# Will this change to a Trainium2 kernel pass its check?

The kernel runs 3 model parts in a row (pythia1b, helium, granmoe) on the 8 cores of one Trainium2 chip. It is written with Tile and Bass and kept as a source tree under src/, which a build step joins into one file. The check builds it, runs it in the instruction-level simulator with the race detector on, and compares the outputs with a reference. The source before the change passes.

## The change

~~~diff
--- a/src/common/arena.py
+++ b/src/common/arena.py
@@ -1,7 +1,7 @@
 from concourse import mybir
 from src.common.names import BF, F32
 REGIONS = {
-    "const": 2720,
+    "const": 2816,
     "late": 12288,
     "small": 12288,
     "mlp": 73728,
--- a/src/common/kernel.py
+++ b/src/common/kernel.py
@@ -1,3 +1,4 @@
+from src.common import setup
 from src.common.arena import Arena
 from src.common.banks import Banks
 from src.common.order import Count
@@ -9,9 +10,12 @@
         self.banks = Banks(tc.nc)
         self.pe, self.act, self.dve, self.pool = (Count(tc, n) for n in ("pe", "act", "dve", "pool"))
         self.stream = Stream(self)
-        self.counts = [self.pe, self.act, self.dve, self.pool, *self.stream.lanes]
+        self.small = [Count(tc, f"small{i}") for i in range(2)]
+        self.counts = [self.pe, self.act, self.dve, self.pool, *self.small, *self.stream.lanes]
         self.mark = {}
         self.section = None
+    def col(self, name, i):
+        return setup.column(self, name, i)
     def use(self, constant):
         if self.section is not None:
             self.section.constants[constant.name] = constant
--- a/src/common/setup.py
+++ b/src/common/setup.py
@@ -1,19 +1,27 @@
 from src.common import constants
 from src.common.names import BF, F32, P
-from src.common.vectors import Vectors
-def consts(k):
-    nc, place = k.nc, k.arena.place
+from src.common.vectors import FIRST, SECOND, Vectors
+def place(k):
+    place = k.arena.place
     k.ident = place("const", 0, "ident", [P, P], BF, (0, 10))
     k.ones = place("const", 256, "ones", [P, P], BF, (0, 10))
     k.mask = place("const", 512, "mask", [96, 192], BF, (0, 3))
     k.swap = place("const", 896, "swap", [64, 64], BF, (0, 2))
-    k.half = place("const", 1792, "minus_half", [P, 2], F32, (0, 10))
-    k.eps = place("const", 2272, "eps", [P, 1], F32, (0, 10))
+    k.eps = place("const", 2272, "eps", [P, 2], F32, (0, 10))
+    k.vectors = [Vectors(k, 1024, FIRST, "a"), Vectors(k, 2304, SECOND, "b")]
+def early(k):
+    nc = k.nc
     constants.identity(nc, k.ident[:])
-    nc.vector.memset(k.half[:], -0.5)
-    nc.vector.memset(k.eps[:], 1e-6)
+    nc.vector.memset(k.eps[:, 0:1], 1e-6)
+    nc.vector.memset(k.eps[:, 1:2], 1e-5)
     nc.vector.memset(k.ones[:], 1.0)
     constants.swap_matrix(nc, k.swap[:], 32)
     constants.causal_mask(nc, k.mask[:], 96)
-    k.vec = Vectors(k)
+def column(k, name, i):
+    v = k.vectors[0] if name in k.vectors[0].first else k.vectors[1]
+    at = v.first[name] + i
+    return k.use(v.cols)[:, at:at + 1]
+def columns(k, name, n):
+    v = k.vectors[0] if name in k.vectors[0].first else k.vectors[1]
+    return k.use(v.cols)[:, v.first[name]:v.first[name] + n]
 
--- a/src/common/stream.py
+++ b/src/common/stream.py
@@ -14,6 +14,10 @@
         self.last[i] = self.lanes[i].up(queue.dma_start(out=dst, in_=src), by=16)
         s.frees(self.last[i], tensor)
         return self.last[i]
+    def batch(self, s, count, loads, queue):
+        for _, dst, src in loads:
+            mark = count.up(queue.dma_start(out=dst, in_=src), by=16)
+        s.frees(mark, *(tensor for tensor, _, _ in loads))
     def run(self, s, loads):
         for tensor, dst, src in loads:
             self.load(s, tensor, dst, src)
--- a/src/common/vectors.py
+++ b/src/common/vectors.py
@@ -1,27 +1,28 @@
+from src.common import evacuate, transpose
 from src.common.names import BF, F32, P
-VECTORS = [("pythia1b_g_a", 16), ("pythia1b_b_a", 16), ("pythia1b_g_m", 16), ("pythia1b_b_m", 16), ("pythia1b_b_q", 2),
-           ("pythia1b_b_k", 2), ("pythia1b_b_v", 2), ("pythia1b_b_up", 8), ("pythia1b_b_o", 2), ("pythia1b_b_down", 2),
-           ("helium_g_m", 16), ("granmoe_g_a", 8)]
+FIRST = [("pythia1b_g_a", 16), ("pythia1b_b_a", 16), ("pythia1b_g_m", 16), ("pythia1b_b_m", 16)]
+SECOND = [("pythia1b_b_q", 2), ("pythia1b_b_k", 2), ("pythia1b_b_v", 2), ("pythia1b_b_up", 8), ("pythia1b_b_o", 2),
+          ("pythia1b_b_down", 2), ("helium_g_m", 16), ("granmoe_g_a", 8)]
 class Vectors:
-    def __init__(self, k):
-        self.k = k
+    def __init__(self, k, at, names, set_name):
         place = k.arena.place
-        self.rows = place("const", 1536, "rows", [P, P], BF, (0, 1))
-        self.cols = place("const", 1024, "cols", [P, P], F32, (0, 10))
-        self.first, at = {}, 0
-        for name, n in VECTORS:
-            self.first[name] = at
-            at += n
-    def load(self, k, queues):
-        k.nc.vector.memset(self.rows[:], 0.0)
-        for i, (name, n) in enumerate(VECTORS):
-            at = self.first[name]
-            queues[i % len(queues)].dma_start(out=self.rows[at:at + n, :], in_=k.ins[name][:].rearrange("(k p) -> k p", p=P))
-    def turn(self, k):
-        bank = k.banks.plain()
-        k.nc.tensor.transpose(bank.b[:, 0:P], self.rows[:], k.ident[:])
-        k.nc.vector.tensor_copy(out=self.cols[:], in_=bank.b[:, 0:P])
-    def col(self, name, i):
-        at = self.first[name] + i
-        return self.k.use(self.cols)[:, at:at + 1]
+        self.k, self.names = k, names
+        self.count = sum(n for _, n in names)
+        self.rows = place("const", at, "rows_" + set_name, [self.count, P], BF, (0, 1))
+        self.cols = place("const", at + 256, "cols_" + set_name, [P, self.count], F32, (0, 10))
+        self.first, row = {}, 0
+        for name, n in names:
+            self.first[name] = row
+            row += n
+    def loads(self):
+        rows = lambda name, n: self.rows[self.first[name]:self.first[name] + n, :]
+        return [(self.rows, rows(name, n), self.k.ins[name][:].rearrange("(k p) -> k p", p=P)) for name, n in self.names]
+    def turn(self, s):
+        k, n = self.k, self.count
+        bank = k.banks.next(s)
+        done = transpose.into(k, bank, [(bank.b[:, 0:n], self.rows[:])], n)
+        there = evacuate.copy(k, k.nc.vector, bank, done, self.cols[:], bank.b[:, 0:n])
+        s.frees(done, self.rows)
+        s.frees(there, self.cols)
+        return there
 
--- a/src/granmoe/load.py
+++ b/src/granmoe/load.py
@@ -2,6 +2,9 @@
 from src.granmoe.config import K, TILES
 def tiles(ap):
     return ap.rearrange("(k p) n -> p k n", p=P)
+def angles(k):
+    t = k.gr.angles
+    return [(t, t[:, i, :], k.ins[name][0:1, :].to_broadcast([P, 32])) for i, name in enumerate(("granmoe_cos", "granmoe_sin"))]
 def projections(k):
     p = k.gr
     return [(p.w_q, p.w_q[:], tiles(k.ins["granmoe_w_q"][:, :])),
--- a/src/granmoe/norm.py
+++ b/src/granmoe/norm.py
@@ -1,4 +1,4 @@
-from src.common import fold, rms
+from src.common import fold, rms, setup
 from src.common.names import ACT, ALU
 from src.common.order import wait
 from src.granmoe.config import EPS, K, ROWS
@@ -17,8 +17,7 @@
     bank.free = there = k.dve.up(nc.vector.tensor_copy(out=p.y1[:], in_=out))
     wait(nc.scalar, there)
     squared = k.act.up(nc.scalar.activation(out=p.sq[:], in_=p.y1[:], func=ACT.Square))
-    first = k.vec.first["granmoe_g_a"]
-    gain = k.use(k.vec.cols)[:, first:first + K].unsqueeze(2).to_broadcast([128, K, ROWS])
+    gain = setup.columns(k, "granmoe_g_a", K).unsqueeze(2).to_broadcast([128, K, ROWS])
     h = k.dve.up(nc.vector.tensor_tensor(out=p.h[:], in0=p.y1[:], in1=gain, op=ALU.mult), after=there)
     bank = k.banks.next(s)
     summed = rms.add_squares(k, bank.f[:, 0:ROWS], [p.sq[:, c, :] for c in range(K)], True, True, bank.free, squared)
--- a/src/granmoe/plan.py
+++ b/src/granmoe/plan.py
@@ -6,9 +6,9 @@
         self.w_q = a("tail", 0, "g_w_q", [P, K, P], BF, (0, 9))
         self.w_kv = a("tail", 2048, "g_w_kv", [P, K, P], BF, (0, 9))
         self.rot = a("tail", 4096, "g_rot", [P, 3, P], BF, (0, 9))
-        self.sel = a("att", 9984, "g_sel", [P, 2, P], BF, (0, 0))
-        self.swp = a("att", 10496, "g_swp", [P, 2, P], BF, (0, 0))
-        self.angles = a("att", 11008, "g_angles", [P, 2, 32], BF, (0, 0))
+        self.sel = a("att", 9984, "g_sel", [P, 2, P], BF, (0, 1))
+        self.swp = a("att", 10496, "g_swp", [P, 2, P], BF, (0, 1))
+        self.angles = a("att", 11008, "g_angles", [P, 2, 32], BF, (0, 1))
         self.w_o = a("mlp", 36864, "g_w_o", [P, 2, 1024], BF, (7, 9))
         self.keys = [a("hm", 3072 * j, f"g_keys{j}", [P, 24, 64], BF, (7, 8)) for j in range(3)]
         self.v = [a("att", 5376 + 3072 * j, f"g_v{j}", [P, 24, 64], BF, (5, 9)) for j in range(3)]
--- a/src/helium/norm.py
+++ b/src/helium/norm.py
@@ -6,7 +6,7 @@
     nc, p, marks = k.nc, k.he, []
     for j in range(2):
         for r in range(8):
-            marks.append(k.dve.up(nc.vector.tensor_scalar_mul(p.h[j][:, r, :], k.py.y[j][:, r, :], k.vec.col("helium_g_m", 2 * r + j))))
+            marks.append(k.dve.up(nc.vector.tensor_scalar_mul(p.h[j][:, r, :], k.py.y[j][:, r, :], k.col("helium_g_m", 2 * r + j))))
         s.frees(marks[-1], k.py.y[j])
     return marks
 def squares(k, s):
--- a/src/pythia1b/load.py
+++ b/src/pythia1b/load.py
@@ -1,23 +1,25 @@
 from concourse import bass
 from src.common.names import P
 from src.pythia1b.config import K
-def rows(k):
-    nc, p, x = k.nc, k.py, k.ins["pythia1b_x"]
-    for i, queue in ((0, nc.scalar), (1, nc.sync), (2, nc.scalar)):
-        queue.dma_start(out=p.x[i][:], in_=x[i * P:(i + 1) * P, :])
-def tables(k):
-    nc, p = k.nc, k.py
-    for t, name in zip(p.angles, ("pythia1b_cos", "pythia1b_sin")):
-        for h in range(2):
-            nc.scalar.dma_start(out=t[:, :, 32 * h:32 * h + 32], in_=k.ins[name][:, :].rearrange("(t p) n -> p t n", p=P))
-    nc.sync.dma_start(out=p.xc[:], in_=k.ins["pythia1b_x"][:, bass.ds(k.core * 256, 256)].rearrange("(t p) n -> p t n", p=P))
+def rows(k, s):
+    p, x = k.py, k.ins["pythia1b_x"]
+    for i in range(3):
+        for h, queue in enumerate((k.nc.scalar, k.nc.sync)):
+            cols = slice(1024 * h, 1024 * h + 1024)
+            k.stream.load(s, p.x[i], p.x[i][:, cols], x[i * P:(i + 1) * P, cols], queue)
+def angles(k):
+    names = zip(k.py.angles, ("pythia1b_cos", "pythia1b_sin"))
+    return [(t, t[:, :, 32 * h:32 * h + 32], k.ins[name][:, :].rearrange("(t p) n -> p t n", p=P)) for t, name in names for h in range(2)]
+def residual(k):
+    src = k.ins["pythia1b_x"][:, bass.ds(k.nc.sync.partition_id() * 256, 256)]
+    k.nc.sync.dma_start(out=k.py.xc[:], in_=src.rearrange("(t p) n -> p t n", p=P))
 def weights(k):
     p = k.py
     w = lambda n: k.ins["pythia1b_" + n]
     tiles = lambda ap: ap.rearrange("(k p) n -> p k n", p=P)
     loads = []
     for t, n in ((p.w_k, "w_k"), (p.w_q, "w_q"), (p.w_v, "w_v")):
-        loads += [(t, t[:, c:c + 4, :], tiles(w(n)[P * c:P * (c + 4), :])) for c in range(0, K, 4)]
+        loads += [(t, t[:, c:c + 8, :], tiles(w(n)[P * c:P * (c + 8), :])) for c in range(0, K, 8)]
     loads += [(t, t[:], tiles(w("w_up")[512 * i:512 * i + 512, :])) for i, t in enumerate(p.w_up)]
     loads += [(p.w_o, p.w_o[:], tiles(w("w_o")[:, :]))]
     loads += [(t, t[:], tiles(w("w_down")[256 * i:256 * i + 256, :])) for i, t in enumerate(p.w_down)]
--- a/src/pythia1b/mix.py
+++ b/src/pythia1b/mix.py
@@ -26,7 +26,7 @@
         bank = k.banks.next(s)
         pairs = [(p.v[0:n, j, m * P:(m + 1) * P], p.pt[half][0:n, j, :]) for j, n in key_tiles(half)]
         done = matmul.group(k, bank, bank.f[:, 0:HALF], pairs, k.mark["pt", half])
-        there = evacuate.add_column(k, nc.vector, bank, done, p.mix[half][:, m, :], bank.f[:, 0:HALF], k.vec.col("pythia1b_b_v", m))
+        there = evacuate.add_column(k, nc.vector, bank, done, p.mix[half][:, m, :], bank.f[:, 0:HALF], k.col("pythia1b_b_v", m))
     k.mark["mix", half] = there
     s.frees(there, p.mix[half])
     s.frees(done, p.v, p.pt[half])
--- a/src/pythia1b/norm.py
+++ b/src/pythia1b/norm.py
@@ -1,42 +1,54 @@
 from src.common import evacuate, transpose
 from src.common.names import ACT, ALU, P
 from src.common.order import Section, wait
-from src.pythia1b.config import EPS
-def statistics(k, i):
+def chunk(k, i, c):
+    k.mark["stats"] = k.dve.up(k.nc.vector.bn_stats(out=k.py.stats[:, i, c, :], in_=k.py.x[i][:, 512 * c:512 * c + 512]))
+def root(k, i):
     nc, p = k.nc, k.py
-    mv = lambda c: p.mv[:, i, c:c + 1]
-    for c in range(4):
-        m = k.dve.up(nc.vector.bn_stats(out=p.stats[:, i, c, :], in_=p.x[i][:, 512 * c:512 * c + 512]))
-    m = k.dve.up(nc.vector.bn_aggr(out=p.mv[:, i, 0:2], in_=p.stats[:, i]), after=m)
-    wait(nc.gpsimd, m)
-    m = k.pool.up(nc.gpsimd.tensor_scalar_add(mv(3), mv(1), EPS))
-    m = k.pool.up(nc.gpsimd.tensor_tensor(out=mv(2), in0=mv(3), in1=k.use(k.half)[:, 0:1], op=ALU.pow), after=m)
+    m = k.dve.up(nc.vector.bn_aggr(out=p.mv[:, i, 0:2], in_=p.stats[:, i]), after=k.mark["stats"])
+    wait(nc.scalar, m)
+    return k.act.up(nc.scalar.activation(out=p.mv[:, i, 2:3], in_=p.mv[:, i, 1:2], func=ACT.Sqrt, bias=k.use(k.eps)[:, 1:2], scale=1.0))
+def factors(k, i, m):
+    nc, p = k.nc, k.py
+    wait(nc.vector, m)
+    m = k.dve.up(nc.vector.reciprocal(out=p.mv[:, i, 3:4], in_=p.mv[:, i, 2:3]))
     if i == 2:
         return m
-    m = k.pool.up(nc.gpsimd.tensor_tensor(out=mv(4), in0=mv(0), in1=mv(2), op=ALU.mult), after=m)
-    return k.pool.up(nc.gpsimd.tensor_scalar_mul(mv(4), mv(4), -1.0), after=m)
+    return k.dve.up(nc.vector.scalar_tensor_tensor(out=p.mv[:, i, 4:5], in0=p.mv[:, i, 0:1], scalar=-1.0, in1=p.mv[:, i, 3:4], op0=ALU.mult, op1=ALU.mult), after=m)
+def scale_on_act(k, i, m):
+    nc, p = k.nc, k.py
+    wait(nc.scalar, m)
+    return k.act.up(nc.scalar.activation(out=p.x[i][:], in_=p.x[i][:], func=ACT.Identity, bias=p.mv[:, i, 4:5], scale=p.mv[:, i, 3:4]))
+def turn(k, s, i, h, m, reader):
+    nc, p = k.nc, k.py
+    bank = k.banks.next(s)
+    pairs = [(bank.b[:, c * P:(c + 1) * P], p.x[i][:, (8 * h + c) * P:(8 * h + c + 1) * P]) for c in range(8)]
+    done = transpose.into(k, bank, pairs, P, m)
+    evacuate.copy(k, reader, bank, done, p.xt[:, 8 * h:8 * h + 8, i * P:(i + 1) * P], bank.b.rearrange("p (c t) -> p c t", c=8))
+    s.frees(bank.free, p.xt)
+    s.frees(done, p.x[i])
 def emit(k):
     nc, p = k.nc, k.py
+    act, dve = nc.scalar, nc.vector
     with Section(k) as s:
+        for c in range(4):
+            chunk(k, 0, c)
+        roots = [root(k, 0)]
         scaled = []
-        for i in range(3):
-            m = statistics(k, i)
-            if i < 2:
-                wait(nc.scalar, m)
-                scaled.append(k.act.up(nc.scalar.activation(out=p.x[i][:], in_=p.x[i][:], func=ACT.Identity, bias=p.mv[:, i, 4:5], scale=p.mv[:, i, 2:3])))
-            else:
-                wait(nc.vector, m)
-                scaled.append(k.dve.up(nc.vector.tensor_scalar(out=p.x[i][:], in0=p.x[i][:], scalar1=p.mv[:, i, 0:1], scalar2=p.mv[:, i, 2:3], op0=ALU.subtract, op1=ALU.mult)))
-        readers = [nc.scalar, nc.scalar, nc.scalar, nc.vector, nc.vector, nc.scalar]
-        for i in range(3):
-            for h in range(2):
-                bank = k.banks.next(s)
-                pairs = [(bank.b[:, c * P:(c + 1) * P], p.x[i][:, (8 * h + c) * P:(8 * h + c + 1) * P]) for c in range(8)]
-                turned = transpose.into(k, bank, pairs, P, scaled[i])
-                evacuate.copy(k, readers[2 * i + h], bank, turned, p.xt[:, 8 * h:8 * h + 8, i * P:(i + 1) * P], bank.b.rearrange("p (c t) -> p c t", c=8))
-                s.frees(bank.free, p.xt)
-            s.frees(turned, p.x[i])
-        s.frees(scaled[2], p.stats)
+        for i in (1, 2):
+            for c in range(4):
+                chunk(k, i, c)
+                if c == 1:
+                    scaled.append(scale_on_act(k, i - 1, factors(k, i - 1, roots[-1])))
+            roots.append(root(k, i))
+            turn(k, s, i - 1, 0, scaled[i - 1], act)
+            if i == 2:
+                m = factors(k, 2, roots[2])
+                halves = [k.dve.up(dve.tensor_scalar(out=p.x[2][:, 1024 * h:1024 * h + 1024], in0=p.x[2][:, 1024 * h:1024 * h + 1024],
+                                                     scalar1=p.mv[:, 2, 0:1], scalar2=p.mv[:, 2, 3:4], op0=ALU.subtract, op1=ALU.mult), after=m) for h in range(2)]
+            turn(k, s, i - 1, 1, scaled[i - 1], (act, dve)[i - 1])
+        turn(k, s, 2, 0, halves[0], dve)
+        turn(k, s, 2, 1, halves[1], act)
+        s.frees(halves[1], p.stats, p.mv)
         s.frees(scaled[1], p.mv)
-        s.frees(scaled[2], p.mv)
 
--- a/src/pythia1b/plan.py
+++ b/src/pythia1b/plan.py
@@ -13,12 +13,12 @@
         self.w_o = a("mlp", 0, "w_o", [P, 2, 2048], BF, (0, 9))
         self.w_up = [a("mlp", 8192 * (1 + i), f"w_up{i}", [P, 4, 1024], BF, (0, 6)) for i in range(4)]
         self.w_down = [a("mlp", 8192 * (5 + i), f"w_down{i}", [P, 2, 2048], BF, (0, 9)) for i in range(4)]
-        self.stats = a("const", 1824, "stats", [P, 3, 4, 6], F32, (1, 1))
-        self.mv = a("const", 2112, "mv", [P, 3, 5], F32, (1, 1))
-        self.soft = a("const", 2176, "soft", [Q, 4, 4], F32, (3, 4))
-        self.bias = a("const", 2240, "bias_od", [P, 2], F32, (0, 10))
-        self.xc = a("att", 0, "xc", [P, 3, 256], BF, (0, 0))
-        self.angles = [a("att", 1536 + 384 * i, f"angles{i}", [P, 3, 64], BF, (0, 0)) for i in range(2)]
+        self.stats = a("att", 5376, "stats", [P, 3, 4, 6], F32, (1, 1))
+        self.mv = a("att", 5664, "mv", [P, 3, 5], F32, (1, 1))
+        self.soft = a("const", 1536, "soft", [Q, 4, 4], F32, (3, 4))
+        self.bias = a("const", 1600, "bias_od", [P, 2], F32, (0, 10))
+        self.xc = a("att", 0, "xc", [P, 3, 256], BF, (0, 3))
+        self.angles = [a("att", 1536 + 384 * i, f"angles{i}", [P, 3, 64], BF, (0, 1)) for i in range(2)]
         self.xct = a("att", 2304, "xct", [P, 2, ROWS], BF, (0, 10))
         self.cos = a("att", 3840, "cos", [64, ROWS], BF, (0, 2))
         self.sin = a("att", 4608, "sin", [64, ROWS], BF, (0, 2))
--- a/src/pythia1b/project.py
+++ b/src/pythia1b/project.py
@@ -1,11 +1,11 @@
 from src.common import evacuate, matmul
 from src.common.names import ALU, P
 from src.common.order import Section, wait
-from src.pythia1b import rotary
+from src.pythia1b import rotary, tables
 from src.pythia1b.config import K, ROWS, SCALE
 def affine(k, out, gain, bias, c):
     nc, p = k.nc, k.py
-    return k.dve.up(nc.vector.tensor_scalar(out=out[:, c, :], in0=p.xt[:, c, :], scalar1=k.vec.col(gain, c), scalar2=k.vec.col(bias, c), op0=ALU.mult, op1=ALU.add))
+    return k.dve.up(nc.vector.tensor_scalar(out=out[:, c, :], in0=p.xt[:, c, :], scalar1=k.col(gain, c), scalar2=k.col(bias, c), op0=ALU.mult, op1=ALU.add))
 def side(k, s, name, m, marks=None):
     nc, p = k.nc, k.py
     w, out = (p.w_k, p.k) if name == "k" else (p.w_q, p.q)
@@ -15,7 +15,7 @@
         wait(nc.tensor, marks and marks[c])
         inst = nc.tensor.matmul(bank.f[:, 0:ROWS], lhsT=w[:, c, m * P:(m + 1) * P], rhs=p.ha[:, c, :], start=c == 0, stop=c == K - 1)
     done = k.pe.up(inst)
-    column = k.vec.col("pythia1b_b_" + name, m)
+    column = k.col("pythia1b_b_" + name, m)
     if name == "k":
         evacuate.add_column(k, nc.scalar, bank, done, out[:, m, :], bank.f[:, 0:ROWS], column)
     else:
@@ -30,11 +30,14 @@
 def emit(k):
     p = k.py
     with Section(k) as s:
+        wait(k.nc.vector, k.vectors[0].turn(s))
         ready = [affine(k, p.ha, "pythia1b_g_a", "pythia1b_b_a", c) for c in range(K)]
         for c in range(K):
             hm = affine(k, p.hm, "pythia1b_g_m", "pythia1b_b_m", c)
         _, k0 = side(k, s, "k", 0, ready)
         done_k, k1 = side(k, s, "k", 1)
+        k.vectors[1].turn(s)
+        tables.angles(k, s)
         _, q0 = side(k, s, "q", 0)
         turned_k = rotary.turn(k, s, p.k, k0)
         done_q, q1 = side(k, s, "q", 1)
--- a/src/pythia1b/tables.py
+++ b/src/pythia1b/tables.py
@@ -1,17 +1,25 @@
-from src.common.names import P
+from src.common import evacuate, transpose
+from src.common.names import ALU, P
 from src.pythia1b.config import ROWS
-def emit(k):
+def angles(k, s):
+    p = k.py
+    for table, t in zip(p.angles, (p.cos, p.sin)):
+        bank = k.banks.next(s)
+        pairs = [(bank.b[0:64, i * P:(i + 1) * P], table[:, i, :]) for i in range(3)]
+        done = transpose.into(k, bank, pairs, P)
+        there = evacuate.copy(k, k.nc.vector, bank, done, t[:], bank.b[0:64, 0:ROWS])
+        s.frees(done, table)
+        s.frees(there, t)
+    return there
+def residual(k, s):
     nc, p = k.nc, k.py
     for j in range(2):
-        bank = k.banks.plain()
-        for i in range(3):
-            nc.tensor.transpose(bank.b[:, i * P:(i + 1) * P], p.xc[:, i, j * P:(j + 1) * P], k.ident[:])
-        nc.vector.tensor_copy(out=p.xct[:, j, :], in_=bank.b[:, 0:ROWS])
-    for table, t in zip(p.angles, (p.cos, p.sin)):
-        bank = k.banks.plain()
-        for i in range(3):
-            nc.tensor.transpose(bank.b[0:64, i * P:(i + 1) * P], table[:, i, :], k.ident[:])
-        nc.vector.tensor_copy(out=t[:], in_=bank.b[0:64, 0:ROWS])
-    for j in range(2):
-        nc.vector.tensor_add(out=p.bias[:, j:j + 1], in0=k.vec.col("pythia1b_b_o", j), in1=k.vec.col("pythia1b_b_down", j))
+        bank = k.banks.next(s)
+        pairs = [(bank.b[:, i * P:(i + 1) * P], p.xc[:, i, j * P:(j + 1) * P]) for i in range(3)]
+        done = transpose.into(k, bank, pairs, P)
+        there = evacuate.copy(k, nc.vector, bank, done, p.xct[:, j, :], bank.b[:, 0:ROWS])
+        s.frees(done, p.xc)
+        s.frees(there, p.xct)
+        there = k.dve.up(nc.vector.tensor_tensor(out=p.bias[:, j:j + 1], in0=k.col("pythia1b_b_o", j), in1=k.col("pythia1b_b_down", j), op=ALU.add))
+        s.frees(there, p.bias)
 
--- a/src/pythia1b/up.py
+++ b/src/pythia1b/up.py
@@ -8,7 +8,7 @@
     pairs = [(p.w_up[c // 4][:, c % 4, f * P:(f + 1) * P], p.hm[:, c, columns(half)]) for c in range(K)]
     done = matmul.group(k, bank, bank.f[:, 0:HALF], pairs)
     wait(nc.scalar, done)
-    bank.free = k.act.up(nc.scalar.activation(out=p.hid[half][f][:], in_=bank.f[:, 0:HALF], func=ACT.Gelu_apprx_tanh, bias=k.vec.col("pythia1b_b_up", f), scale=1.0))
+    bank.free = k.act.up(nc.scalar.activation(out=p.hid[half][f][:], in_=bank.f[:, 0:HALF], func=ACT.Gelu_apprx_tanh, bias=k.col("pythia1b_b_up", f), scale=1.0))
     k.mark["hid", half, f] = bank.free
     s.frees(bank.free, p.hid[half][f])
     s.frees(done, p.hm, *p.w_up)
--- a/src/schedule.py
+++ b/src/schedule.py
@@ -13,7 +13,7 @@
 EVEN, ODD = range(0, 16, 2), range(1, 16, 2)
 def run(tc, ins, outs):
     k = Kernel(tc, ins, outs)
-    k.core = k.nc.partition_id()
+    setup.place(k)
     k.py, k.he, k.gr = PythiaPlan(k), HeliumPlan(k), GranmoePlan(k)
     targets = [*k.py.recv[LATE], *k.py.recv[EARLY], *k.py.y, k.he.recv, k.he.last_recv, k.gr.recv, *k.py.dram, k.he.dram]
     with tc.manual_schedule():
@@ -27,25 +27,25 @@
         k.x.close()
     k.arena.close()
 def first_rows(k):
-    load.rows(k)
-    setup.consts(k)
-    k.vec.load(k, [k.nc.scalar, k.nc.sync])
-    load.tables(k)
-    k.nc.scalar.dma_start(out=k.gr.angles[:, 0, :], in_=k.ins["granmoe_cos"][0:1, :].to_broadcast([128, 32]))
-    k.nc.scalar.dma_start(out=k.gr.angles[:, 1, :], in_=k.ins["granmoe_sin"][0:1, :].to_broadcast([128, 32]))
+    weights = load.weights(k)
     with Section(k) as s:
-        k.stream.run(s, load.weights(k))
+        load.rows(k, s)
+        k.stream.batch(s, k.small[0], k.vectors[0].loads(), k.nc.scalar)
+        k.stream.run(s, weights[:2])
+        k.stream.batch(s, k.small[1], k.vectors[1].loads() + load.angles(k) + granmoe_load.angles(k), k.nc.sync)
+        k.stream.run(s, weights[2:])
         k.stream.run(s, granmoe_load.projections(k))
-    k.vec.turn(k)
-    tables.emit(k)
+    load.residual(k)
+    setup.early(k)
+    norm.emit(k)
     rotation.emit(k)
-    norm.emit(k)
     project.emit(k)
 def attention_and_late_rows(k):
     p = k.py
     with Section(k) as s:
         k.stream.run(s, helium_load.gate_up(k))
         scores.emit(k, s)
+        tables.residual(k, s)
         up.tiles(k, s, LATE, (0, 1))
         mix.turn(k, s, LATE)
         up.tiles(k, s, LATE, (2,))
~~~

## Review

The diff reorders first_rows in src/schedule.py: loads but for the xc load now go through k.stream and k.small inside a Section, and norm.emit precedes rotation.emit. What stands in src/schedule.py before and after first_rows, including the sections and the manual_schedule block that the hunk names?

~~~text
$ cat -n src/schedule.py | sed -n '1,80p'
1	from src.common import rows, setup
2	from src.common.exchange import Exchange
3	from src.common.kernel import Kernel
4	from src.common.order import Section
5	from src.granmoe import keys, load as granmoe_load, mix as granmoe_mix, norm as granmoe_norm, output, project as granmoe_project
6	from src.granmoe import rotation, scores as granmoe_scores
7	from src.granmoe.plan import Plan as GranmoePlan
8	from src.helium import down as helium_down, fold as helium_fold, gate, load as helium_load, norm as helium_norm
9	from src.helium.plan import Plan as HeliumPlan
10	from src.pythia1b import down, fold, load, mix, norm, project, scores, tables, up
11	from src.pythia1b.config import EARLY, LATE
12	from src.pythia1b.plan import Plan as PythiaPlan
13	EVEN, ODD = range(0, 16, 2), range(1, 16, 2)
14	def run(tc, ins, outs):
15	    k = Kernel(tc, ins, outs)
16	    k.core = k.nc.partition_id()
17	    k.py, k.he, k.gr = PythiaPlan(k), HeliumPlan(k), GranmoePlan(k)
18	    targets = [*k.py.recv[LATE], *k.py.recv[EARLY], *k.py.y, k.he.recv, k.he.last_recv, k.gr.recv, *k.py.dram, k.he.dram]
19	    with tc.manual_schedule():
20	        k.x = Exchange(k, [t[:] if len(t.shape) < 3 or t not in (*k.py.dram, k.he.dram) else t[:, :, :] for t in targets], 14)
21	        first_rows(k)
22	        attention_and_late_rows(k)
23	        late_exchange(k)
24	        helium(k)
25	        granmoe(k)
26	        ends(k)
27	        k.x.close()
28	    k.arena.close()
29	def first_rows(k):
30	    load.rows(k)
31	    setup.consts(k)
32	    k.vec.load(k, [k.nc.scalar, k.nc.sync])
33	    load.tables(k)
34	    k.nc.scalar.dma_start(out=k.gr.angles[:, 0, :], in_=k.ins["granmoe_cos"][0:1, :].to_broadcast([128, 32]))
35	    k.nc.scalar.dma_start(out=k.gr.angles[:, 1, :], in_=k.ins["granmoe_sin"][0:1, :].to_broadcast([128, 32]))
36	    with Section(k) as s:
37	        k.stream.run(s, load.weights(k))
38	        k.stream.run(s, granmoe_load.projections(k))
39	    k.vec.turn(k)
40	    tables.emit(k)
41	    rotation.emit(k)
42	    norm.emit(k)
43	    project.emit(k)
44	def attention_and_late_rows(k):
45	    p = k.py
46	    with Section(k) as s:
47	        k.stream.run(s, helium_load.gate_up(k))
48	        scores.emit(k, s)
49	        up.tiles(k, s, LATE, (0, 1))
50	        mix.turn(k, s, LATE)
51	        up.tiles(k, s, LATE, (2,))
52	        mix.values(k, s, LATE)
53	        up.tiles(k, s, LATE, (3,))
54	        mix.turn(k, s, EARLY)
55	        up.tiles(k, s, LATE, (4,))
56	        mix.values(k, s, EARLY)
57	        up.tiles(k, s, LATE, (5, 6, 7))
58	        s.frees(k.mark["scores"], p.q, p.k)
59	    for j, which in enumerate((EVEN, ODD)):
60	        with Section(k) as s:
61	            if j == 0:
62	                k.stream.run(s, granmoe_load.cache(k, "v"))
63	            down.tiles(k, s, LATE, which)
64	        k.x.scatter_parts(p.recv[LATE][j][:], p.part[LATE][j][:])
65	def late_exchange(k):
66	    p = k.py
67	    with Section(k) as s:
68	        up.tiles(k, s, EARLY, (0, 1, 2))
69	        fold.tile(k, s, LATE, 0)
70	    k.x.gather_tiles(p.y[0][:], p.own[LATE][0][:])
71	    with Section(k) as s:
72	        fold.tile(k, s, LATE, 1)
73	    k.x.gather_tiles(p.y[1][:], p.own[LATE][1][:])
74	    with Section(k) as s:
75	        up.tiles(k, s, EARLY, (3, 4, 5, 6, 7))
76	    with Section(k) as s:
77	        k.stream.run(s, helium_load.down(k))
78	        k.stream.run(s, granmoe_load.cache(k, "k"))
79	        k.stream.run(s, granmoe_load.output(k))
80	def helium(k):
~~~

Those lines show first_rows ran the row, vector and table loads outside a Section, inside manual_schedule, before the weights. The diff moves them, but for the xc load, into Section(k) with s.frees, Count.up and wait. How do Section, Count and wait in src/common/order.py, imported in the diff, order instructions and constants?

~~~text
$ cat -n src/common/order.py | sed -n '1,80p'
1	class Count:
2	    def __init__(self, tc, name):
3	        self.name, self.sem = name, tc.alloc_semaphore(name)
4	        self.n = 0
5	        self.entry = 0
6	        self.seen = {}
7	    def up(self, inst, after=None, by=1):
8	        if after is not None and after[1] > after[0].entry:
9	            inst.wait_op(after[0].sem, after[1] - after[0].entry, "sem-ge")
10	        inst.then_inc(self.sem, by)
11	        self.n += by
12	        return self, self.n
13	def wait(engine, *marks):
14	    for mark in marks:
15	        if mark is None:
16	            continue
17	        count, value = mark
18	        if value > count.entry and value > count.seen.get(engine, 0):
19	            engine.wait_ge(count.sem, value - count.entry)
20	            count.seen[engine] = value
21	class Section:
22	    def __init__(self, k):
23	        self.k, self.done, self.last, self.constants = k, {}, {}, {}
24	    def __enter__(self):
25	        for count in self.k.counts:
26	            count.entry = count.n
27	            count.seen = {}
28	        self.guard = self.k.tc.tile_critical(done=self.done)
29	        self.guard.__enter__()
30	        self.banks = {}
31	        self.k.section = self
32	        return self
33	    def frees(self, mark, *tensors):
34	        count, value = mark
35	        assert value > count.entry, "a mark from before this section"
36	        for t in tensors:
37	            before = self.last.get((t.name, count.name))
38	            self.last[t.name, count.name] = (count, max(value, before[1] if before else 0), t)
39	    def __exit__(self, *exc):
40	        if exc[0] is None:
41	            for bank in self.banks.values():
42	                if bank.free is not None and bank.free[1] > bank.free[0].entry:
43	                    self.frees(bank.free, bank.tensor)
44	            for count, value, t in self.last.values():
45	                self.done.setdefault((count.sem, value - count.entry), []).append(t[:])
46	            for count in self.k.counts:
47	                if count.n > count.entry:
48	                    self.done.setdefault((count.sem, count.n - count.entry), [])
49	            if self.done:
50	                self.done[next(iter(self.done))].extend(t[:] for t in self.constants.values())
51	            self.k.section = None
52	        return self.guard.__exit__(*exc)
~~~

order.py lines 21-52 show a Section opens tile_critical with counts rebased at entry, and lists each freed tensor at its marks, and the constants it uses under the first key of done. The diff calls evacuate.copy, transpose.into, banks.next and k.stream. What waits, banks and counts do those files in src/common set?

~~~text
$ grep -rnE '^.*(def |wait|up\(|bank|return|lanes|queue|last|free).*$' src/common
src/common/evacuate.py:2:from src.common.order import wait
src/common/evacuate.py:3:def copy(k, engine, bank, ready, out, in_):
src/common/evacuate.py:4:    wait(engine, ready)
src/common/evacuate.py:6:        bank.free = k.act.up(engine.copy(out=out, in_=in_))
src/common/evacuate.py:8:        bank.free = k.dve.up(engine.tensor_copy(out=out, in_=in_))
src/common/evacuate.py:9:    return bank.free
src/common/evacuate.py:10:def add_column(k, engine, bank, ready, out, in_, column):
src/common/evacuate.py:11:    wait(engine, ready)
src/common/evacuate.py:13:        bank.free = k.act.up(engine.activation(out=out, in_=in_, func=ACT.Identity, bias=column, scale=1.0))
src/common/evacuate.py:15:        bank.free = k.dve.up(engine.tensor_scalar_add(out, in_, column))
src/common/evacuate.py:16:    return bank.free
src/common/evacuate.py:17:def add_then_scale(k, bank, ready, out, in_, column, factor):
src/common/evacuate.py:18:    wait(k.nc.vector, ready)
src/common/evacuate.py:19:    bank.free = k.dve.up(k.nc.vector.tensor_scalar(out=out, in0=in_, scalar1=column, scalar2=factor, op0=ALU.add, op1=ALU.mult))
src/common/evacuate.py:20:    return bank.free
src/common/transpose.py:1:from src.common.order import wait
src/common/transpose.py:2:def into(k, bank, pairs, rows, *marks):
src/common/transpose.py:4:    wait(nc.tensor, bank.free, *marks)
src/common/transpose.py:7:    return k.pe.up(inst)
src/common/arena.py:16:    def __init__(self, nc):
src/common/arena.py:26:    def close(self):
src/common/arena.py:28:    def place(self, region, at, name, shape, dtype, phases):
src/common/arena.py:38:        return self.nc.alloc_sbuf_tensor_at(name, shape, dtype, offset=self.base + lo)
src/common/banks.py:3:    def __init__(self, nc, i):
src/common/banks.py:4:        self.tensor = nc.alloc_psum_tensor(f"bank{i}", [P, 512], F32)
src/common/banks.py:7:        self.free = None
src/common/banks.py:9:    def __init__(self, nc):
src/common/banks.py:12:    def next(self, section):
src/common/banks.py:13:        bank = self.ring[self.turn % 8]
src/common/banks.py:15:        section.banks[bank.tensor.name] = bank
src/common/banks.py:16:        return bank
src/common/banks.py:17:    def plain(self):
src/common/banks.py:18:        bank = self.ring[self.turn % 8]
src/common/banks.py:20:        return bank
src/common/stream.py:1:from src.common.order import Count, wait
src/common/stream.py:4:    def __init__(self, k):
src/common/stream.py:6:        self.lanes = [Count(k.tc, f"lane{i}") for i in range(LANES)]
src/common/stream.py:7:        self.last = [None] * LANES
src/common/stream.py:9:    def load(self, s, tensor, dst, src, queue=None):
src/common/stream.py:12:        queue = queue or self.nc.sync
(128 lines in all)
~~~

Evacuate.py lines 10-16 print one wait, on ready, in add_column; whether its column is guarded is open. The diff drops k.core, k.vec and k.half, widens k.eps, and turns SECOND after two key sides. Which lines of src still use those names or call add_column, and which columns feed them?

~~~text
$ grep -rnE 'k\.core|k\.half|\.eps|k\.vec|partition_id|add_column|\.mv\b|\.stats\b|add_then_scale|\.bias\b|def use' src
src/schedule.py:16:    k.core = k.nc.partition_id()
src/schedule.py:32:    k.vec.load(k, [k.nc.scalar, k.nc.sync])
src/schedule.py:39:    k.vec.turn(k)
src/common/evacuate.py:10:def add_column(k, engine, bank, ready, out, in_, column):
src/common/evacuate.py:17:def add_then_scale(k, bank, ready, out, in_, column, factor):
src/common/setup.py:10:    k.half = place("const", 1792, "minus_half", [P, 2], F32, (0, 10))
src/common/setup.py:11:    k.eps = place("const", 2272, "eps", [P, 1], F32, (0, 10))
src/common/setup.py:13:    nc.vector.memset(k.half[:], -0.5)
src/common/setup.py:14:    nc.vector.memset(k.eps[:], 1e-6)
src/common/setup.py:18:    k.vec = Vectors(k)
src/common/kernel.py:15:    def use(self, constant):
src/pythia1b/mix.py:29:        there = evacuate.add_column(k, nc.vector, bank, done, p.mix[half][:, m, :], bank.f[:, 0:HALF], k.vec.col("pythia1b_b_v", m))
src/pythia1b/norm.py:7:    mv = lambda c: p.mv[:, i, c:c + 1]
src/pythia1b/norm.py:9:        m = k.dve.up(nc.vector.bn_stats(out=p.stats[:, i, c, :], in_=p.x[i][:, 512 * c:512 * c + 512]))
src/pythia1b/norm.py:10:    m = k.dve.up(nc.vector.bn_aggr(out=p.mv[:, i, 0:2], in_=p.stats[:, i]), after=m)
src/pythia1b/norm.py:13:    m = k.pool.up(nc.gpsimd.tensor_tensor(out=mv(2), in0=mv(3), in1=k.use(k.half)[:, 0:1], op=ALU.pow), after=m)
src/pythia1b/norm.py:26:                scaled.append(k.act.up(nc.scalar.activation(out=p.x[i][:], in_=p.x[i][:], func=ACT.Identity, bias=p.mv[:, i, 4:5], scale=p.mv[:, i, 2:3])))
src/pythia1b/norm.py:29:                scaled.append(k.dve.up(nc.vector.tensor_scalar(out=p.x[i][:], in0=p.x[i][:], scalar1=p.mv[:, i, 0:1], scalar2=p.mv[:, i, 2:3], op0=ALU.subtract, op1=ALU.mult)))
src/pythia1b/norm.py:39:        s.frees(scaled[2], p.stats)
src/pythia1b/norm.py:40:        s.frees(scaled[1], p.mv)
src/pythia1b/norm.py:41:        s.frees(scaled[2], p.mv)
src/pythia1b/tables.py:16:        nc.vector.tensor_add(out=p.bias[:, j:j + 1], in0=k.vec.col("pythia1b_b_o", j), in1=k.vec.col("pythia1b_b_down", j))
src/pythia1b/project.py:8:    return k.dve.up(nc.vector.tensor_scalar(out=out[:, c, :], in0=p.xt[:, c, :], scalar1=k.vec.col(gain, c), scalar2=k.vec.col(bias, c), op0=ALU.mult, op1=ALU.add))
src/pythia1b/project.py:18:    column = k.vec.col("pythia1b_b_" + name, m)
src/pythia1b/project.py:20:        evacuate.add_column(k, nc.scalar, bank, done, out[:, m, :], bank.f[:, 0:ROWS], column)
src/pythia1b/project.py:22:        evacuate.add_then_scale(k, bank, done, out[:, m, :], bank.f[:, 0:ROWS], column, SCALE)
src/pythia1b/plan.py:16:        self.stats = a("const", 1824, "stats", [P, 3, 4, 6], F32, (1, 1))
src/pythia1b/plan.py:17:        self.mv = a("const", 2112, "mv", [P, 3, 5], F32, (1, 1))
src/pythia1b/plan.py:19:        self.bias = a("const", 2240, "bias_od", [P, 2], F32, (0, 10))
src/pythia1b/fold.py:8:    there = evacuate.add_column(k, nc.vector, bank, done, out[:], bank.f[:, 0:HALF], p.bias[:, j:j + 1])
src/pythia1b/fold.py:10:    s.frees(there, out, p.bias)
src/pythia1b/up.py:11:    bank.free = k.act.up(nc.scalar.activation(out=p.hid[half][f][:], in_=bank.f[:, 0:HALF], func=ACT.Gelu_apprx_tanh, bias=k.vec.col("pythia1b_b_up", f), scale=1.0))
src/pythia1b/load.py:13:    nc.sync.dma_start(out=p.xc[:], in_=k.ins["pythia1b_x"][:, bass.ds(k.core * 256, 256)].rearrange("(t p) n -> p t n", p=P))
src/granmoe/norm.py:20:    first = k.vec.first["granmoe_g_a"]
src/granmoe/norm.py:21:    gain = k.use(k.vec.cols)[:, first:first + K].unsqueeze(2).to_broadcast([128, K, ROWS])
src/granmoe/norm.py:25:    root = rms.inverse_root(k, bank, summed, bank.f[:, 0:ROWS], p.root[:], 128 * K, k.use(k.eps)[:, 0:1])
src/helium/norm.py:9:            marks.append(k.dve.up(nc.vector.tensor_scalar_mul(p.h[j][:, r, :], k.py.y[j][:, r, :], k.vec.col("helium_g_m", 2 * r + j))))
src/helium/norm.py:26:    yield rms.inverse_root(k, bank, read[1], bank.f[:, 0:ROWS], p.root[:], 128 * K, k.use(k.eps)[:, 0:1])
~~~

The earlier grep printed only matching lines of src/common/evacuate.py. The diff turns the SECOND vectors after side k 0 and side k 1, whose bias column is pythia1b_b_k. Does add_column in full put any wait on the column before its read?

~~~text
$ cat -n src/common/evacuate.py | sed -n '1,20p'
1	from src.common.names import ACT, ALU
2	from src.common.order import wait
3	def copy(k, engine, bank, ready, out, in_):
4	    wait(engine, ready)
5	    if engine is k.nc.scalar:
6	        bank.free = k.act.up(engine.copy(out=out, in_=in_))
7	    else:
8	        bank.free = k.dve.up(engine.tensor_copy(out=out, in_=in_))
9	    return bank.free
10	def add_column(k, engine, bank, ready, out, in_, column):
11	    wait(engine, ready)
12	    if engine is k.nc.scalar:
13	        bank.free = k.act.up(engine.activation(out=out, in_=in_, func=ACT.Identity, bias=column, scale=1.0))
14	    else:
15	        bank.free = k.dve.up(engine.tensor_scalar_add(out, in_, column))
16	    return bank.free
17	def add_then_scale(k, bank, ready, out, in_, column, factor):
18	    wait(k.nc.vector, ready)
19	    bank.free = k.dve.up(k.nc.vector.tensor_scalar(out=out, in0=in_, scalar1=column, scalar2=factor, op0=ALU.add, op1=ALU.mult))
20	    return bank.free
~~~

Evacuate.py lines 10-16 show one wait, on ready, and a read of column by an activation on ACT or a tensor_scalar_add on DVE. The grep printed no remaining k.core or k.vec outside lines the diff replaces. How does src/pythia1b/project.py order side k 0 and k 1 against the points where the diff inserts k.vectors[1].turn?

~~~text
$ cat -n src/pythia1b/project.py | sed -n '1,60p'
1	from src.common import evacuate, matmul
2	from src.common.names import ALU, P
3	from src.common.order import Section, wait
4	from src.pythia1b import rotary
5	from src.pythia1b.config import K, ROWS, SCALE
6	def affine(k, out, gain, bias, c):
7	    nc, p = k.nc, k.py
8	    return k.dve.up(nc.vector.tensor_scalar(out=out[:, c, :], in0=p.xt[:, c, :], scalar1=k.vec.col(gain, c), scalar2=k.vec.col(bias, c), op0=ALU.mult, op1=ALU.add))
9	def side(k, s, name, m, marks=None):
10	    nc, p = k.nc, k.py
11	    w, out = (p.w_k, p.k) if name == "k" else (p.w_q, p.q)
12	    bank = k.banks.next(s)
13	    wait(nc.tensor, bank.free)
14	    for c in range(K):
15	        wait(nc.tensor, marks and marks[c])
16	        inst = nc.tensor.matmul(bank.f[:, 0:ROWS], lhsT=w[:, c, m * P:(m + 1) * P], rhs=p.ha[:, c, :], start=c == 0, stop=c == K - 1)
17	    done = k.pe.up(inst)
18	    column = k.vec.col("pythia1b_b_" + name, m)
19	    if name == "k":
20	        evacuate.add_column(k, nc.scalar, bank, done, out[:, m, :], bank.f[:, 0:ROWS], column)
21	    else:
22	        evacuate.add_then_scale(k, bank, done, out[:, m, :], bank.f[:, 0:ROWS], column, SCALE)
23	    return done, bank.free
24	def values(k, s, i):
25	    nc, p = k.nc, k.py
26	    bank = k.banks.next(s)
27	    pairs = [(p.ha[:, c, i * P:(i + 1) * P], p.w_v[:, c, :]) for c in range(K)]
28	    done = matmul.group(k, bank, bank.f[:, 0:256], pairs)
29	    return done, evacuate.copy(k, nc.scalar, bank, done, p.v[:, i, :], bank.f[:, 0:256])
30	def emit(k):
31	    p = k.py
32	    with Section(k) as s:
33	        ready = [affine(k, p.ha, "pythia1b_g_a", "pythia1b_b_a", c) for c in range(K)]
34	        for c in range(K):
35	            hm = affine(k, p.hm, "pythia1b_g_m", "pythia1b_b_m", c)
36	        _, k0 = side(k, s, "k", 0, ready)
37	        done_k, k1 = side(k, s, "k", 1)
38	        _, q0 = side(k, s, "q", 0)
39	        turned_k = rotary.turn(k, s, p.k, k0)
40	        done_q, q1 = side(k, s, "q", 1)
41	        values(k, s, 0)
42	        turned_q = rotary.turn(k, s, p.q, q0)
43	        values(k, s, 1)
44	        done, there = values(k, s, 2)
45	        s.frees(hm, p.xt, p.hm)
46	        s.frees(done, p.ha, p.w_v)
47	        s.frees(done_k, p.w_k)
48	        s.frees(done_q, p.w_q)
49	        s.frees(k1, p.k)
50	        s.frees(turned_k, p.k)
51	        s.frees(turned_q, p.q, p.cos, p.sin, p.turn)
52	        s.frees(q1, p.q)
53	        s.frees(there, p.v)
54	        s.frees(done, k.swap)
~~~

Lines 36-37 of project.py run both key sides before the diff's k.vectors[1].turn, so the activation of side k 0 reads cols_b, in the diff's SECOND, ahead of its DVE writer. What do the library sources say happens at an unwritten read or an unordered access?

~~~text
$ grep -rnE '(?i)uninit|unwritten|never written|before (it|any|being) writ|race.?detect|without.*writ|RaceError|DataRace' lib/concourse
(library or docs, not printed)
~~~

How do the docs treat a read of SBUF that has no writer yet, and when is a race raised instead?

~~~text
$ grep -rnE '(?i)uninit|unwritten|not (been |yet )?writ|never writ|stale|poison|released|race (detect|condition)|is a race|data race' docs
(library or docs, not printed)
~~~

The docs grep did not state the treatment of an unwritten read; it pointed to docs/trainium-docs/programming-models/02-tile.md line 164, within rules on manual sections where the compile stops. Do those rules order accesses inside one tile_critical section, or refuse a read placed ahead of its writer?

~~~text
$ cat -n docs/trainium-docs/programming-models/02-tile.md | sed -n '132,190p'
(library or docs, not printed)
~~~

The page 02-tile.md, lines 153-170, leaves order inside a section's body to the kernel, so nothing there refuses side k 0 reading before its writer. Which message or setting in the library decides what an unwritten SBUF read or an unordered pair gives?

~~~text
$ grep -rnE '(?i)(read|reads|reading).{0,60}(not been written|no write|nothing (has )?wr|undefined|garbage|not written|never|owner|nobody)|uninit|require_finite|nan_fill|fill.{0,20}nan|init.{0,20}nan|check_(init|read|owner)|invalid.?read' lib/concourse
(library or docs, not printed)
~~~

The grep pointed to lib/concourse/timeline_sim.py lines 173-176, where check_uninitialized_reads defaults to True. The diff puts cols_b at const 2560, rows_b at const 2304, and stats and mv at att 5376 and 5664. Who else lies there in src, until which phase, and what does place refuse?

~~~text
$ grep -rnE '"const"|"att"|assert|overlap|phases' src
src/common/arena.py:4:    "const": 2720,
src/common/arena.py:10:    "att": 14592,
src/common/arena.py:28:    def place(self, region, at, name, shape, dtype, phases):
src/common/arena.py:32:        assert at % 32 == 0 and at + size <= REGIONS[region], (name, at, size, REGIONS[region])
src/common/arena.py:36:                assert phases[0] > life[1] or life[0] > phases[1], f"{name} {phases} meets {other} {life}"
src/common/arena.py:37:        self.placed.append((name, lo, lo + size, phases))
src/common/order.py:35:        assert value > count.entry, "a mark from before this section"
src/common/setup.py:6:    k.ident = place("const", 0, "ident", [P, P], BF, (0, 10))
src/common/setup.py:7:    k.ones = place("const", 256, "ones", [P, P], BF, (0, 10))
src/common/setup.py:8:    k.mask = place("const", 512, "mask", [96, 192], BF, (0, 3))
src/common/setup.py:9:    k.swap = place("const", 896, "swap", [64, 64], BF, (0, 2))
src/common/setup.py:10:    k.half = place("const", 1792, "minus_half", [P, 2], F32, (0, 10))
src/common/setup.py:11:    k.eps = place("const", 2272, "eps", [P, 1], F32, (0, 10))
src/common/vectors.py:9:        self.rows = place("const", 1536, "rows", [P, P], BF, (0, 1))
src/common/vectors.py:10:        self.cols = place("const", 1024, "cols", [P, P], F32, (0, 10))
src/pythia1b/plan.py:16:        self.stats = a("const", 1824, "stats", [P, 3, 4, 6], F32, (1, 1))
src/pythia1b/plan.py:17:        self.mv = a("const", 2112, "mv", [P, 3, 5], F32, (1, 1))
src/pythia1b/plan.py:18:        self.soft = a("const", 2176, "soft", [Q, 4, 4], F32, (3, 4))
src/pythia1b/plan.py:19:        self.bias = a("const", 2240, "bias_od", [P, 2], F32, (0, 10))
src/pythia1b/plan.py:20:        self.xc = a("att", 0, "xc", [P, 3, 256], BF, (0, 0))
src/pythia1b/plan.py:21:        self.angles = [a("att", 1536 + 384 * i, f"angles{i}", [P, 3, 64], BF, (0, 0)) for i in range(2)]
src/pythia1b/plan.py:22:        self.xct = a("att", 2304, "xct", [P, 2, ROWS], BF, (0, 10))
src/pythia1b/plan.py:23:        self.cos = a("att", 3840, "cos", [64, ROWS], BF, (0, 2))
src/pythia1b/plan.py:24:        self.sin = a("att", 4608, "sin", [64, ROWS], BF, (0, 2))
src/pythia1b/plan.py:25:        self.k = a("att", 5376, "k", [P, 2, ROWS], BF, (2, 4))
src/pythia1b/plan.py:26:        self.q = a("att", 6912, "q", [P, 2, ROWS], BF, (2, 4))
src/pythia1b/plan.py:27:        self.v = a("att", 8448, "v", [P, 3, 256], BF, (2, 4))
src/pythia1b/plan.py:28:        self.turn = a("att", 9984, "turn", [64, 2, ROWS], F32, (2, 2))
src/pythia1b/plan.py:29:        self.p = [a("att", 9984 + 768 * i, f"p{i}", [Q, ROWS], BF, (3, 4)) for i in range(4)]
src/pythia1b/plan.py:30:        self.pt = [a("att", 3840, "pt_early", [P, 2, HALF], BF, (4, 4)), a("att", 13056, "pt_late", [P, 3, HALF], BF, (4, 4))]
src/pythia1b/plan.py:31:        self.mix = [a("att", 0, "mix_early", [P, 2, HALF], BF, (4, 9)), a("att", 4608, "mix_late", [P, 2, HALF], BF, (4, 5))]
src/granmoe/plan.py:9:        self.sel = a("att", 9984, "g_sel", [P, 2, P], BF, (0, 0))
src/granmoe/plan.py:10:        self.swp = a("att", 10496, "g_swp", [P, 2, P], BF, (0, 0))
src/granmoe/plan.py:11:        self.angles = a("att", 11008, "g_angles", [P, 2, 32], BF, (0, 0))
src/granmoe/plan.py:14:        self.v = [a("att", 5376 + 3072 * j, f"g_v{j}", [P, 24, 64], BF, (5, 9)) for j in range(3)]
src/build.py:87:            assert isinstance(n.ctx, ast.Load) and n.lineno == n.end_lineno, f"{at}: not supported"
~~~

Arena.py line 32 refuses a misaligned offset or one past the region's end, and line 36 phases that meet where the bytes overlap: cols_b at 2560 meets no printed placement, and stats and mv in phase 1 precede k at (2,4). The diff calls nc.sync.partition_id. Does an engine own that method, and what text goes with the uninitialized check?

~~~text
$ grep -rnE 'def partition_id|sync\.partition_id|[Uu]ninitialized.?read|reads? uninitialized|asked for a race|race is raised|read of uninit' lib/concourse
(library or docs, not printed)
~~~

The grep showed nc.sync.partition_id in use in integration.py line 3338 and an uninitialized-read flag that defaults to True, but not its text. Open: stream lanes, rotary and transpose bodies were not read whole. Does the check stop at the bias read of side k 0, or name something earlier?

## Verdict

1. The change splits the vectors. FIRST is turned at the top of project.emit; SECOND, which holds pythia1b_b_k, only after both key sides. 2. Before, k.vec.turn stood in schedule.py line 39 as ordinary code ahead of project.emit, and order.py lines 28-29 open a critical section with done=, in which, by 02-tile.md line 153, an access follows what came earlier on the same tensor. 3. Now the bias write lies inside the same section, where 02-tile.md lines 169-170 leave order to the kernel. 4. project.py lines 36-37 emit side k 0 and k 1; lines 18-20 pass the b_k column to add_column on ACT. evacuate.py lines 10-13 wait only for ready, the PE mark. PE has the 16 matmuls of k 1 and the transpose still ahead, and DVE copies cols_b after that. So ACT likely reads cols_b first. This likely fires. 5. Memory: cols_b starts at const 2560, and 42 F32 columns end at 2728, below 2816; the "const" grep shows no other tile there, so the bytes likely hold nothing written. stats, mv at att 5376, 5664 in phase 1 precede k in (2,4). 6. norm: the diff's waits on DVE and ACT marks precede each use, and each mark is that of an instruction emitted earlier, so likely no race and no deadlock. 7. Open: later DVE reads of cols_b and cos without a mark may race, and the stream lanes were not read whole; both weigh less. 8. An unordered pair could be named data race, but the read comes before the write, and check_uninitialized_reads defaults to True, so the bad read likely stops the run.

Forecast: bad read.

## The check

~~~text
tile_stack_pythia1b_helium_granmoe.py: 48 modules, 1225 lines
E   concourse.bass_interp.WorkerFailure: Worker process crashed during simulation: 1 (exit code 1), 2 (exit code 1), 3 (exit code 1), 4 (exit code 1), 5 (exit code 1), 6 (exit code 1), 7 (exit code 1), 8 (exit code 1)
E   Worker 1 raised RuntimeError: Attempt to read data for sbuf tensor timed_kernel/cols_b_102 (id: 15) accessed memory that's uninitialized [len(self.mem_ids) = 151]
E   caused by RuntimeError: in instruction I-575: OpDebugInfo(OpDebugInfoData { op_name: None, tensorizer_id: None, filename: Some("tile_stack_pythia1b_helium_granmoe.py"), lineno: Some(184), bass_funcname: Some("common_evacuate__add_column"), kernel_name: Some("test_tile_stack_pythia1b_helium_granmoe:timed_kernel"), 
E   (The other workers' errors are in this exception's `raised`, and on stderr.)
1 failed
~~~

## Finding the cause

The output names cols_b, uninitialized, read by common_evacuate__add_column. The same section now also builds cos and sin through tables.angles. Do the readers of cos and sin in src/pythia1b/rotary.py, called from project.py, wait on marks that come after those copies?

~~~text
$ cat -n src/pythia1b/rotary.py | sed -n '1,50p'
1	from src.common import matmul
2	from src.common.names import ALU
3	from src.common.order import wait
4	from src.pythia1b.config import ROWS
5	def turn(k, s, t, there):
6	    nc, p = k.nc, k.py
7	    bank = k.banks.next(s)
8	    swapped = matmul.group(k, bank, bank.f[0:64, 0:ROWS], [(k.swap[:], t[0:64, 0, :])], there)
9	    wait(nc.vector, there, k.mark.get("turned"))
10	    a = k.dve.up(nc.vector.tensor_tensor(out=p.turn[:, 0, :], in0=t[0:64, 0, :], in1=p.cos[:], op=ALU.mult))
11	    wait(nc.vector, swapped)
12	    bank.free = k.dve.up(nc.vector.tensor_tensor(out=p.turn[:, 1, :], in0=bank.f[0:64, 0:ROWS], in1=p.sin[:], op=ALU.mult))
13	    k.mark["turned"] = k.dve.up(nc.vector.tensor_tensor(out=t[0:64, 0, :], in0=p.turn[:, 0, :], in1=p.turn[:, 1, :], op=ALU.add), after=bank.free)
14	    return k.mark["turned"]
~~~

Rotary.py lines 9-12 read cos and sin on DVE with waits on the rotary operand, on the last rotary turn and on PE, not on the DVE copies of tables.angles. The docs grep pointed to docs/trainium-docs/engines/02-vector-engine.md lines 325-354. When is a DVE read behind a DVE write ordered without a semaphore?

~~~text
$ cat -n docs/trainium-docs/engines/02-vector-engine.md | sed -n '318,362p'
(library or docs, not printed)
~~~

In rotary.py, cos and sin have neither a mark nor a wait of their own. Does the race detector's stub say how it judges such a pair on one engine?

~~~text
$ grep -rnE '(?i)same.engine|in.order|program order|retire|happens.before|pipelin' lib/concourse/race_detector.pyi
(nothing)
~~~

The grep of the race detector stub printed nothing, so how it judges cos and sin on DVE stays open. The cause of the printed failure is settled by project.py and evacuate.py. Does turning SECOND ahead of both key sides, with ACT and DVE waiting on the copy, pass the check?

The message names cols_b as uninitialized in an instruction of common_evacuate__add_column. The diff for src/pythia1b/project.py puts k.vectors[1].turn(s) behind side k 0 and side k 1, yet side reads column pythia1b_b_k, which the diff places in SECOND, through add_column on ACT. evacuate.py lines 11-13 wait for the PE mark of the key matmuls and for no DVE mark. PE finishes k 0, ACT reads the bias, and the transpose that feeds the DVE copy into cols_b still stands behind the matmuls of k 1. In the old code k.vec.turn ran before the section. The patch does both: it puts the turn ahead of the first key side, and adds waits on its mark on ACT and on DVE, which reads the query bias from the same tile in add_then_scale.

~~~diff
--- a/src/pythia1b/project.py
+++ b/src/pythia1b/project.py
@@ -34,9 +34,11 @@
         ready = [affine(k, p.ha, "pythia1b_g_a", "pythia1b_b_a", c) for c in range(K)]
         for c in range(K):
             hm = affine(k, p.hm, "pythia1b_g_m", "pythia1b_b_m", c)
+        turned = k.vectors[1].turn(s)
+        wait(k.nc.scalar, turned)
+        wait(k.nc.vector, turned)
         _, k0 = side(k, s, "k", 0, ready)
         done_k, k1 = side(k, s, "k", 1)
-        k.vectors[1].turn(s)
         tables.angles(k, s)
         _, q0 = side(k, s, "q", 0)
         turned_k = rotary.turn(k, s, p.k, k0)
~~~

The uninitialized read of cols_b should be gone, since ACT reads the key bias only after the DVE copy. The check likely passes; the remaining doubt is the DVE read of cos and sin in rotary.py, which carries no mark of the copies in tables.angles and could be named a race.

~~~text
tile_stack_pythia1b_helium_granmoe.py: 48 modules, 1227 lines
E   concourse.bass_interp.WorkerRaceCondition: Worker process crashed during simulation: 1 (exit code 1), 2 (exit code 1), 3 (exit code 1), 4 (exit code 1), 5 (exit code 1), 6 (exit code 1), 7 (exit code 1), 8 (exit code 1)
E   Worker 1 raised bass_rust.RaceCondition: Single-core race (core 0)
E   READ(timed_kernel/cos_129) without proper synchronization with prior op WRITE(timed_kernel/cos_129) which is DVE instruction #67, but this READ is only synchronized with DVE instructions through #66.
E   Prior Instruction I-603 : DVE TensorCopy wait:S[pe]>=11 out=[dt.bfloat16@timed_kernel/cos_129_set:[[384, 64], [1, 384]]] in=[dt.bfloat16@bank2_set:[[1024, 64], [1, 384]]]  update:S[dve]++1 layer=timed_kernel
E   Current Instruction I-630 : DVE TensorTensor wait:S[DVE_88]>=8 out=[dt.float32@timed_kernel/turn_134_set:[[768, 64], [1, 384]]] in=[dt.bfloat16@timed_kernel/k_131_set:[[768, 64], [1, 384]], dt.bfloat16@timed_kernel/cos_129_set:[[384, 64], [1, 384]]] op=AluOpType.mult  update:S[dve]++1 layer=timed_kernel
E   Prior WRITE AP: PhysicalAccessPattern(ap=[[384, 64], [1, 384]], offset=0, dtype=dt.bfloat16, dynamic_ap_info=None, memref='timed_kernel/cos_129', memsetref='timed_kernel/cos_129_set', shape_register=None, bass_ap=None)
E   Current READ AP: PhysicalAccessPattern(ap=[[384, 64], [1, 384]], offset=0, dtype=dt.bfloat16, dynamic_ap_info=None, memref='timed_kernel/cos_129', memsetref='timed_kernel/cos_129_set', shape_register=None, bass_ap=None)
E   Shadow view of prior WRITE:394
E   Shadow view of current READ:394
E   Prior Instruction Traceback:
E     File "test_sim_stack_pythia1b_helium_granmoe.py", line 1161, in test_tile_stack_pythia1b_helium_granmoe
E       _rtest()
E     File "test_sim_stack_pythia1b_helium_granmoe.py", line 867, in test_tile_stack_pythia1b_helium_granmoe
E       _ret = tile_stack_pythia1b_helium_granmoe_kernel(tc, ins, outs)
E     File "src/main.py:15, in tile_stack_pythia1b_helium_granmoe_kernel
E       schedule__run(tc, ins, outs)
E     File "src/schedule.py:21, in schedule__run
E       schedule__first_rows(k)
E     File "src/schedule.py:42, in schedule__first_rows
E       pythia1b_project__emit(k)
E     File "src/pythia1b/project.py:42, in pythia1b_project__emit
E       pythia1b_tables__angles(k, s)
E     File "src/pythia1b/tables.py:10, in pythia1b_tables__angles
E       there = common_evacuate__copy(k, k.nc.vector, bank, done, t[:], bank.b[0:64, 0:pythia1b_config__ROWS])
E     File "src/common/evacuate.py:8, in common_evacuate__copy
E       bank.free = k.dve.up(engine.tensor_copy(out=out, in_=in_))
E   Current Instruction Traceback:
E     File "test_sim_stack_pythia1b_helium_granmoe.py", line 1161, in test_tile_stack_pythia1b_helium_granmoe
E       _rtest()
E     File "test_sim_stack_pythia1b_helium_granmoe.py", line 867, in test_tile_stack_pythia1b_helium_granmoe
E       _ret = tile_stack_pythia1b_helium_granmoe_kernel(tc, ins, outs)
E     File "src/main.py:15, in tile_stack_pythia1b_helium_granmoe_kernel
E       schedule__run(tc, ins, outs)
E     File "src/schedule.py:21, in schedule__run
E       schedule__first_rows(k)
E     File "src/schedule.py:42, in schedule__first_rows
E       pythia1b_project__emit(k)
E     File "src/pythia1b/project.py:44, in pythia1b_project__emit
E       turned_k = pythia1b_rotary__turn(k, s, p.k, k0)
E     File "src/pythia1b/rotary.py:10, in pythia1b_rotary__turn
E       a = k.dve.up(nc.vector.tensor_tensor(out=p.turn[:, 0, :], in0=t[0:64, 0, :], in1=p.cos[:], op=common_names__ALU.mult))
E   caused by RuntimeError: in instruction I-630: OpDebugInfo(OpDebugInfoData { op_name: None, tensorizer_id: None, filename: Some("tile_stack_pythia1b_helium_granmoe.py"), lineno: Some(955), bass_funcname: Some("pythia1b_rotary__turn"), kernel_name: Some("test_tile_stack_pythia1b_helium_granmoe:timed_kernel"), 
E   (The other workers' errors are in this exception's `raised`, and on stderr.)
1 failed
~~~

The read of cols_b no longer stops the run: a RaceCondition now names cos, DVE write number 67 from tables.angles, read in rotary.py line 10 while synchronized through 66. Does one DVE wait on the mark that tables.angles returns pass the check?

The message names the DVE TensorCopy into cos, number 67, and the DVE multiply of rotary.py line 10, which is synchronized with DVE through number 66. The diff builds cos and sin inside the section of project.emit, while the old tables.emit wrote them in ordinary code before it, where Tile added the wait. In the changed project.py the mark that tables.angles returns is dropped, and rotary.py line 9 waits for the key mark of ACT. The returned mark is that of the sin copy, the later of the two, so a DVE wait on it covers cos, sin and also the earlier cols_b copy; the separate DVE wait on cols_b is then redundant.

~~~diff
--- a/src/pythia1b/project.py
+++ b/src/pythia1b/project.py
@@ -36,10 +36,9 @@
             hm = affine(k, p.hm, "pythia1b_g_m", "pythia1b_b_m", c)
         turned = k.vectors[1].turn(s)
         wait(k.nc.scalar, turned)
-        wait(k.nc.vector, turned)
         _, k0 = side(k, s, "k", 0, ready)
         done_k, k1 = side(k, s, "k", 1)
-        tables.angles(k, s)
+        wait(k.nc.vector, tables.angles(k, s))
         _, q0 = side(k, s, "q", 0)
         turned_k = rotary.turn(k, s, p.k, k0)
         done_q, q1 = side(k, s, "q", 1)
~~~

The race on cos should be gone, and sin and cols_b are covered by the same DVE count. The check likely passes; if another fault appears, it likely lies in a later section, such as tables.residual or its readers, whose order has not yet been exercised by a run.

~~~text
tile_stack_pythia1b_helium_granmoe.py: 48 modules, 1226 lines
Relative error of output 0 in the simulator: 4.121e-03
Relative error of output 1 in the simulator: 4.894e-03
Relative error of output 2 in the simulator: 4.996e-03
1 passed
~~~

The fix was run again with one part left out at a time (lines of the changed kernel):
- src/pythia1b/project.py:37: needed; without it: E   concourse.bass_interp.WorkerFailure: Worker process crashed during simulation: 1 (exit code 1), 2 (exit code 1), 3 (exit code 1), 4 (exit code 1), 5 (exit code 1), 6 (exit code 1), 7 (exit code 1)
- src/pythia1b/project.py:39: needed; without it: E   concourse.bass_interp.WorkerRaceCondition: Worker process crashed during simulation: 1 (exit code 1), 2 (exit code 1), 3 (exit code 1), 4 (exit code 1), 5 (exit code 1), 6 (exit code 1), 7 (exit c

## Why

The change copies cols_b inside the section of src/pythia1b/project.py, behind both key sides. In evacuate.py their add_column on ACT waits for the PE mark alone, and the first run stopped in add_column on cols_b as uninitialized. The first try brought in the earlier turn and the ACT wait together, and the rerun without line 37 lacks both, so the runs do not isolate the wait from the order.

That try slipped in leaving the DVE read of cos without a wait on its copy: the next run raised RaceCondition on cos, DVE write 67, read in src/pythia1b/rotary.py while synchronized through 66. With a DVE wait on the mark of tables.angles, the check passed.

In these runs, the key bias and cos failed when copied inside their reader's section with no wait for the copy ahead of the read, and held when copied before that section or with such a wait.

Read before the verdict: src/schedule.py:1-80, src/common/order.py:1-80, src/common/evacuate.py:1-20, src/pythia1b/project.py:1-60, docs/trainium-docs/programming-models/02-tile.md:132-190.
